# Will this change to a Trainium2 kernel pass its check?

The kernel runs 3 model parts in a row (bertb, ebf, cerebras) on the 8 cores of one Trainium2 chip. It is written with Tile and Bass and kept as a source tree under src/, which a build step joins into one file. The check builds it, runs it in the instruction-level simulator with the race detector on, and compares the outputs with a reference. The source before the change passes.

## The change

~~~diff
--- a/src/bertb/attention.py
+++ b/src/bertb/attention.py
@@ -1,6 +1,6 @@
 from src.bertb import qkv
 from src.bertb.config import HEADS, PARTS, T
-from src.common.attention import Group, Pipeline, Unit
+from src.common.attention_twice import Group, TwoPass
 from src.common.types import P
 def run(ctx):
     nc, mem = ctx.nc, ctx.mem
@@ -10,10 +10,9 @@
         mix = mem[f"b.mix{part}"]
         nc.gpsimd.memset(mix[64:, :, 1, :], 0.0)
         for head in range(HEADS):
-            units = [Unit(qT[:, head, start + i * P : start + (i + 1) * P], kT[:, head // 2, :]) for i in range(tiles)]
             base = head % 2 * 64
             out = mix[base : base + 64, :, head // 2, :].rearrange("p c (i u) -> p c i u", i=tiles)
-            groups.append(Group(units, [v[:, t, head, :] for t in range(T // P)], out, "(i c u) -> c i u", mix[:]))
-    pipe = Pipeline(ctx, "b", groups, qkv.values(ctx), P, T, ((0, 3), (3, 3)), 5, lambda u, c: ("dve", "act")[c])
-    pipe.run([qT[:], kT[:], v[:], ctx.consts.ident[:]])
+            values = [v[:, t, head, :] for t in range(T // P)]
+            groups.append(Group(qT[:, head, start : start + tiles * P], kT[:, head, :], 64 - base, values, out, "(i c u) -> c i u", mix[:]))
+    TwoPass(ctx, "b", groups, qkv.values(ctx), T).run([kT[:], v[:], ctx.consts.ident[:]], qT[:])
 
--- a/src/bertb/loads.py
+++ b/src/bertb/loads.py
@@ -11,13 +11,16 @@
             stream.load(tile, [(tile[:], part_rows(ctx, part).rearrange("(u h i) d -> h u i d", h=2, i=m)[h])])
             if h == 0 and part == "B":
                 weight(ctx, "b.wk", "bertb_w_k")
+                _columns(ctx)
+    for n in "qv":
+        weight(ctx, f"b.w{n}", f"bertb_w_{n}")
+    stream.load(mem["b.bv"], [repeated(mem["b.bv"], ins["bertb_b_v"])])
+def _columns(ctx):
+    ins = ctx.ins
     cols = ctx.share["b.cols"] = Columns(ctx, "b", {
         "q0": column(ins["bertb_b_q"][:P]), "q1": column(ins["bertb_b_q"][P:]),
         "k0": column(ins["bertb_b_k"][:P]), "k1": column(ins["bertb_b_k"][P:]), "up": spread(ins["bertb_b_up"])})
-    cols.load(ctx)
-    for n in "qv":
-        weight(ctx, f"b.w{n}", f"bertb_w_{n}")
-    stream.load(mem["b.bv"], [repeated(mem["b.bv"], ins["bertb_b_v"])])
+    ctx.stream.load(cols.raw, list(cols.loads()))
 def part_rows(ctx, part):
     x = ctx.ins["bertb_x"]
     return x[:A_TOKENS, :] if part == "A" else x[A_TOKENS:, :]
--- a/src/bertb/plan.py
+++ b/src/bertb/plan.py
@@ -11,12 +11,12 @@
         Buf("b.raw", (32,), "b.in", "b.qkv"),
         Buf("b.cols", (32,), "b.in", "b.up", F32),
         Buf("b.rows", (2, D), "b.in", "b.down", parts=1),
-        Buf("b.kT", (2, T), "b.qkv", "b.att"),
+        Buf("b.kT", (HEADS, T), "b.qkv", "b.att"),
         Buf("b.qT", (HEADS, T // 2), "b.qkv", "b.att"),
         Buf("b.v", (T // 128, HEADS, 128), "b.qkv", "b.att"),
-        *(Buf(f"b.p{i}", (T,), "b.att", "b.att") for i in range(4)),
         *(Buf(f"b.pT{i}", (T // 128, 384), "b.att", "b.att") for i in range(2)),
-        Buf("b.peak", (4,), "b.att", "b.att", F32),
+        Buf("b.part", (2, 3, 3), "b.att", "b.att", F32),
+        Buf("b.top", (2, 3), "b.att", "b.att"),
         *(Buf(f"b.{n}", (384,), "b.att", "b.att", F32, parts=64) for n in ("log", "inv")),
         Buf("b.wo", (8, D), "b.in", "b.mix"),
         Buf("b.wup", (KT, FF), "b.in", "b.up"),
--- a/src/bertb/qkv.py
+++ b/src/bertb/qkv.py
@@ -1,5 +1,5 @@
 import concourse.bass as bass
-from src.bertb.config import GROUP, KT, T
+from src.bertb.config import GROUP, HEADS, KT, T
 from src.common import evac
 from src.common.arena import Ring
 from src.common.attention import Values
@@ -10,9 +10,13 @@
 COLUMNS = ((0, "B", 0), (0, "A", 384), (1, "B", 640), (1, "A", 1024))
 HALF = T // 2
 def prepare(ctx):
-    ctx.nc.gpsimd.memset(ctx.mem["b.qT"][:], 0.0)
-    ctx.nc.gpsimd.memset(ctx.mem["b.kT"][64:, 1, :], 0.0)
-    ctx.nc.gpsimd.memset(ctx.mem["b.v"][:, :, :, 64:], 1.0)
+    nc, mem = ctx.nc, ctx.mem
+    nc.gpsimd.memset(mem["b.kT"][:], 0.0)
+    for head in range(HEADS):
+        row = 64 - head % 2 * 64
+        nc.gpsimd.memset(mem["b.kT"][row : row + 1, head, :], 1.0)
+    nc.gpsimd.memset(mem["b.qT"][:], 0.0)
+    nc.gpsimd.memset(mem["b.v"][:, :, :, 64:], 1.0)
 def run(ctx):
     mem, cols = ctx.mem, ctx.share["b.cols"]
     turns, acc = Ring(mem, (4, 5, 6, 7)), Ring(mem, (0, 1, 2, 3))
@@ -26,7 +30,9 @@
         n = tiles * P
         for slot, parts in ((0, P), (1, 64)):
             ps = _project(ctx, acc, "k", slot, parts, xT[:, :, start : start + n])
-            evac.add_bias(ctx.nc, "act", mem["b.kT"][:parts, slot, start : start + n], ps, cols.col(f"k{slot}", 0, parts))
+            for base in range(0, parts, 64):
+                out = mem["b.kT"][base : base + 64, 2 * slot + base // 64, start : start + n]
+                evac.add_bias(ctx.nc, "act", out, ps[base : base + 64], cols.col(f"k{slot}", 0, 64, base))
     own = HALF * (ctx.pid % 2)
     for start, n in ((384, 256), (0, 384)):
         for slot, parts in ((0, P), (1, 64)):
--- a/src/common/attention.py
+++ b/src/common/attention.py
@@ -1,7 +1,7 @@
 from dataclasses import dataclass
 from src.common import evac, softmax
 from src.common.matmul import accumulate, chunks
-from src.common.types import AF, ALU, BF16, P
+from src.common.types import BF16, P
 ENGINES = ("dve", "act")
 @dataclass
 class Unit:
@@ -167,10 +167,7 @@
     def _queue(self, engine):
         return self.nc.vector if engine == "dve" else self.nc.scalar
     def _value_copy(self, i):
-        out = self.values.out[i]
-        in_ = self._value_bank(i).rearrange("p t (h e) -> p t h e", h=out.shape[2])
-        self.nc.vector.wait_ge(self.sem["V"], i + 1)
-        self.nc.vector.tensor_tensor(out=out, in0=in_, in1=self.values.bias, op=ALU.add).then_inc(self.sem["B"], 1)
+        softmax.biased_values(self.nc, self.sem, i, self.values, self._value_bank(i))
     def _peak(self, u):
         nc, i = self.nc, u % 4
         nc.vector.wait_ge(self.sem["S"], u + 1)
@@ -195,19 +192,7 @@
             out = self.pT[g % 2][:, a : a + m, i * self.n : (i + 1) * self.n]
             evac.copy(self.nc, engine, out, self.t[:, :m, :]).then_inc(self.sem[engine], 1)
     def _invert(self, g):
-        nc, sem, width = self.nc, self.sem, len(self.groups[g].units) * self.n
-        nc.scalar.wait_ge(sem["A"], g + 1)
-        nc.scalar.activation(self.log[:64, :width], self.acc[64:, :width], AF.Ln).then_inc(sem["L"], 1)
-        nc.scalar.wait_ge(sem["L"], 2 * g + 1)
-        if g:
-            nc.scalar.wait_ge(sem["N"], g)
-        nc.scalar.activation(self.inv[:64, :width], self.log[:64, :width], AF.Exp, scale=-1.0).then_inc(sem["L"], 1)
+        softmax.invert_sums(self.nc, self.sem, g, self.acc, self.log, self.inv, len(self.groups[g].units) * self.n)
     def _normalize(self, g):
-        nc, group = self.nc, self.groups[g]
-        width = len(group.units) * self.n
-        nc.vector.wait_ge(self.sem["L"], 2 * g + 2)
-        left, right = group.order.split("->")
-        sizes = dict(zip(right.split(), group.out.shape[1:]))
-        in0, in1 = (ap[:64, :width].rearrange(f"p {left}-> p {right}", **sizes) for ap in (self.acc, self.inv))
-        nc.vector.tensor_tensor(out=group.out, in0=in0, in1=in1, op=ALU.mult).then_inc(self.sem["N"], 1)
+        softmax.scale_rows(self.nc, self.sem, g, self.groups[g], self.acc, self.inv, len(self.groups[g].units) * self.n)
 
--- /dev/null
+++ b/src/common/attention_twice.py
@@ -0,0 +1,182 @@
+from dataclasses import dataclass
+from src.common import softmax
+from src.common.matmul import accumulate, chunks
+from src.common.types import AF, ALU, AX, P
+@dataclass
+class Group:
+    q: object
+    k: object
+    row: int
+    v: list
+    out: object
+    order: str
+    tile: object
+    @property
+    def width(self):
+        return self.q.shape[1]
+    @property
+    def units(self):
+        return self.width // P
+class TwoPass:
+    RING = 3
+    SLOTS = ((3, 4), (5, 6))
+    def __init__(self, ctx, name, groups, values, keys):
+        self.ctx, self.nc, self.groups, self.values, self.keys = ctx, ctx.nc, groups, values, keys
+        mem, self.tiles = ctx.mem, keys // P
+        self.ring = [mem.bank(b, (P, 512)) for b in range(self.RING)]
+        self.slots = [mem.bank(a, (P, 1024)) for a, _ in self.SLOTS]
+        self.acc = mem.bank(7, (P, 512))
+        self.pT = [mem[f"{name}.pT{i}"] for i in range(2)]
+        self.part, self.top, self.log, self.inv = (mem[f"{name}.{n}"] for n in ("part", "top", "log", "inv"))
+        self.sem = {k: ctx.tc.alloc_semaphore(f"{name}_{k}") for k in "SMCXEALNVB"}
+        self.pieces = chunks(keys, 512)
+        self.entries = [e for g, x in enumerate(groups) for e in (*(("max", g, u, c) for u in range(x.units) for c in range(len(self.pieces))), ("row", g))]
+        self.entry = {e: n for n, e in enumerate(self.entries)}
+        self.steps = [(g, a, n) for g, x in enumerate(groups) for a, n in chunks(self.tiles, 1024 // (512 if x.width > 256 else 256))]
+        self.step = {(g, a): i for i, (g, a, _) in enumerate(self.steps)}
+    def run(self, reads, rows):
+        sem, groups = self.sem, len(self.groups)
+        done = {
+            (sem["S"], len(self.entries)): [*reads, self.top[:]], (sem["M"], len(self.entries)): [*(t[:] for t in self.ring), self.part[:]],
+            (sem["C"], groups): [], (sem["X"], len(self.steps)): [*reads, rows], (sem["E"], len(self.steps)): [t[:] for t in self.slots],
+            (sem["A"], groups): [*reads, *(t[:] for t in self.pT)], (sem["L"], 2 * groups): [self.log[:]],
+            (sem["N"], groups): [self.acc[:], self.inv[:]], (sem["V"], len(self.values.out)): self.values.reads,
+            (sem["B"], len(self.values.out)): self.values.reads}
+        for g, group in enumerate(self.groups):
+            done.setdefault((sem["N"], g + 1), []).append(group.tile)
+        with self.ctx.tc.tile_critical(name="attention_twice", done=done):
+            self._pe()
+            self._dve()
+            self._act()
+    def _first(self, g):
+        return [e for e in self.entries if e[1] == g and e[0] == "max"] if g < len(self.groups) else []
+    def _pe(self):
+        values = list(range(len(self.values.out)))
+        for n, e in enumerate(self._first(0)):
+            self._scores(e)
+            if n >= self.RING - 1 and values:
+                self._value(values.pop(0))
+        for i in values:
+            self._value(i)
+        self._row(0)
+        for g in range(len(self.groups)):
+            steps = [s for s in self.steps if s[0] == g]
+            ahead = self._first(g + 1)
+            share = -(-len(ahead) // max(1, len(steps) - 1))
+            for i, (_, a, n) in enumerate(steps):
+                self._second(g, a, n)
+                for e in ahead[i * share : (i + 1) * share]:
+                    self._scores(e)
+                if i:
+                    self._product(*steps[i - 1])
+            if g + 1 < len(self.groups):
+                self._row(g + 1)
+            self._product(*steps[-1])
+    def _dve(self):
+        values = list(range(len(self.values.out)))
+        for n, e in enumerate(self._first(0)):
+            self._peak(e)
+            if n >= self.RING - 1 and values:
+                self._value_copy(values.pop(0))
+        self._combine(0)
+        for i in values:
+            self._value_copy(i)
+        self._row_copy(0)
+        for g in range(len(self.groups)):
+            for e in self._first(g + 1):
+                self._peak(e)
+            if g + 1 < len(self.groups):
+                self._combine(g + 1)
+            if g:
+                self._normalize(g - 1)
+            if g + 1 < len(self.groups):
+                self._row_copy(g + 1)
+        self._normalize(len(self.groups) - 1)
+    def _act(self):
+        for g in range(len(self.groups)):
+            for i, s in enumerate([s for s in self.steps if s[0] == g]):
+                self._exp(*s)
+                if i == 0 and g:
+                    self._invert(g - 1)
+        self._invert(len(self.groups) - 1)
+    def _free(self, n):
+        if n >= self.RING:
+            self.nc.tensor.wait_ge(self.sem["M"], n - self.RING + 1)
+        return self.ring[n % self.RING]
+    def _scores(self, e):
+        _, g, u, c = e
+        n, (a, size), group = self.entry[e], self.pieces[c], self.groups[g]
+        out = self._free(n)[:, :size]
+        self.nc.tensor.matmul(out, lhsT=group.q[:, u * P : (u + 1) * P], rhs=group.k[:, a : a + size], start=True, stop=True).then_inc(self.sem["S"], 1)
+    def _peak(self, e):
+        _, g, u, c = e
+        n, size = self.entry[e], self.pieces[c][1]
+        self.nc.vector.wait_ge(self.sem["S"], n + 1)
+        out = self.part[:, g % 2, u, c : c + 1]
+        softmax.negative_peak(self.nc, out, self.ring[n % self.RING][:, :size]).then_inc(self.sem["M"], 1)
+    def _combine(self, g):
+        nc, units = self.nc, self.groups[g].units
+        nc.vector.wait_ge(self.sem["M"], self.entry["row", g])
+        nc.vector.tensor_reduce(out=self.top[:, g % 2, :units], in_=self.part[:, g % 2, :units, :], axis=AX.X, op=ALU.min).then_inc(self.sem["C"], 1)
+    def _row(self, g):
+        nc, group, n = self.nc, self.groups[g], self.entry["row", g]
+        out = self._free(n)
+        nc.tensor.wait_ge(self.sem["C"], g + 1)
+        for u in range(group.units):
+            mine = out[group.row : group.row + 1, u * P : (u + 1) * P]
+            last = nc.tensor.matmul(mine, lhsT=self.top[:, g % 2, u : u + 1], rhs=self.ctx.consts.ident[:], start=True, stop=True)
+        last.then_inc(self.sem["S"], 1)
+    def _row_copy(self, g):
+        nc, group, n = self.nc, self.groups[g], self.entry["row", g]
+        nc.vector.wait_ge(self.sem["S"], n + 1)
+        row = slice(group.row, group.row + 1)
+        nc.vector.tensor_copy(out=group.q[row, :], in_=self.ring[n % self.RING][row, : group.width]).then_inc(self.sem["M"], 1)
+    def _slot(self, g, a, n):
+        width = self.groups[g].width
+        part = 512 if width > 256 else 256
+        return self.slots[self.step[g, a] % 2][:, : n * part].rearrange("p (t w) -> p t w", w=part)[:, :, :width]
+    def _second(self, g, a, n):
+        nc, group, i = self.nc, self.groups[g], self.step[g, a]
+        if a == 0:
+            nc.tensor.wait_ge(self.sem["M"], self.entry["row", g] + 1)
+        if i >= 2:
+            nc.tensor.wait_ge(self.sem["E"], i - 1)
+        elif i == 0:
+            nc.tensor.wait_ge(self.sem["B"], len(self.values.out))
+        out = self._slot(g, a, n)
+        for t in range(n):
+            last = nc.tensor.matmul(out[:, t, :], lhsT=group.k[:, (a + t) * P : (a + t + 1) * P], rhs=group.q, start=True, stop=True)
+        last.then_inc(self.sem["X"], 1)
+    def _exp(self, g, a, n):
+        nc, i = self.nc, self.step[g, a]
+        nc.scalar.wait_ge(self.sem["X"], i + 1)
+        if a == 0 and g > 1:
+            nc.scalar.wait_ge(self.sem["A"], g - 1)
+        out = self.pT[g % 2][:, a : a + n, : self.groups[g].width]
+        nc.scalar.activation(out, self._slot(g, a, n), AF.Exp).then_inc(self.sem["E"], 1)
+    def _product(self, g, a, n):
+        nc, group = self.nc, self.groups[g]
+        nc.tensor.wait_ge(self.sem["E"], self.step[g, a] + 1)
+        if a == 0 and g:
+            nc.tensor.wait_ge(self.sem["N"], g)
+        for t in range(a, a + n):
+            last = nc.tensor.matmul(self.acc[:, : group.width], lhsT=group.v[t], rhs=self.pT[g % 2][:, t, : group.width], start=t == 0, stop=t == self.tiles - 1)
+        if a + n == self.tiles:
+            last.then_inc(self.sem["A"], 1)
+    def _invert(self, g):
+        softmax.invert_sums(self.nc, self.sem, g, self.acc, self.log, self.inv, self.groups[g].width)
+    def _normalize(self, g):
+        softmax.scale_rows(self.nc, self.sem, g, self.groups[g], self.acc, self.inv, self.groups[g].width)
+    def _value_bank(self, i):
+        _, tiles, heads, e = self.values.out[i].shape
+        bank = self.slots[i // 2 % 2][:, i % 2 * 512 : i % 2 * 512 + tiles * heads * e]
+        return bank.rearrange("p (t f) -> p t f", t=tiles)
+    def _value(self, i):
+        if i >= 4:
+            self.nc.tensor.wait_ge(self.sem["B"], i - 3)
+        for j, terms in enumerate(self.values.terms[i]):
+            last = accumulate(self.nc, self._value_bank(i)[:, j, :], terms)
+        last.then_inc(self.sem["V"], 1)
+    def _value_copy(self, i):
+        softmax.biased_values(self.nc, self.sem, i, self.values, self._value_bank(i))
+
--- a/src/common/params.py
+++ b/src/common/params.py
@@ -7,11 +7,14 @@
             self.at[key] = self.n
             self.n += v.shape[1] if len(v.shape) == 2 else v.shape[1] * v.shape[2]
         ctx.nc.gpsimd.memset(self.raw[:], 0.0)
-    def load(self, ctx):
+    def loads(self):
         for key, v in self.vectors.items():
             a, n = self.at[key], v.shape[1] if len(v.shape) == 2 else v.shape[1] * v.shape[2]
             out = self.raw[: v.shape[0], a : a + n]
-            ctx.nc.gpsimd.dma_start(out=out if len(v.shape) == 2 else out.rearrange("p (j m) -> p j m", m=v.shape[2]), in_=v)
+            yield (out if len(v.shape) == 2 else out.rearrange("p (j m) -> p j m", m=v.shape[2])), v
+    def load(self, ctx):
+        for out, in_ in self.loads():
+            ctx.nc.gpsimd.dma_start(out=out, in_=in_)
     def convert(self, ctx):
         ctx.nc.gpsimd.tensor_copy(out=self.cols[:, : self.n], in_=self.raw[:, : self.n])
     def col(self, key, m=0, parts=P, base=0):
--- a/src/common/softmax.py
+++ b/src/common/softmax.py
@@ -10,4 +10,22 @@
     return nc.vector.tensor_reduce(out=peak, in_=s, axis=AX.X, op=ALU.max, negate=True)
 def exp_rows(nc, p, s, peak, total=None):
     return nc.scalar.activation(p, s, AF.Exp, bias=peak, scale=1.0, accum_out=total)
+def biased_values(nc, sem, i, values, bank):
+    out = values.out[i]
+    nc.vector.wait_ge(sem["V"], i + 1)
+    in_ = bank.rearrange("p t (h e) -> p t h e", h=out.shape[2])
+    nc.vector.tensor_tensor(out=out, in0=in_, in1=values.bias, op=ALU.add).then_inc(sem["B"], 1)
+def invert_sums(nc, sem, g, acc, log, inv, width):
+    nc.scalar.wait_ge(sem["A"], g + 1)
+    nc.scalar.activation(log[:64, :width], acc[64:, :width], AF.Ln).then_inc(sem["L"], 1)
+    nc.scalar.wait_ge(sem["L"], 2 * g + 1)
+    if g:
+        nc.scalar.wait_ge(sem["N"], g)
+    nc.scalar.activation(inv[:64, :width], log[:64, :width], AF.Exp, scale=-1.0).then_inc(sem["L"], 1)
+def scale_rows(nc, sem, g, group, acc, inv, width):
+    nc.vector.wait_ge(sem["L"], 2 * g + 2)
+    left, right = group.order.split("->")
+    sizes = dict(zip(right.split(), group.out.shape[1:]))
+    in0, in1 = (ap[:64, :width].rearrange(f"p {left}-> p {right}", **sizes) for ap in (acc, inv))
+    nc.vector.tensor_tensor(out=group.out, in0=in0, in1=in1, op=ALU.mult).then_inc(sem["N"], 1)
 
~~~

## Review

The diff replaces the b attention pipeline with a two-pass form in src/common/attention_twice.py. Which buffers does the b plan place, and between which stages does each buffer live?

~~~text
$ cat -n src/bertb/plan.py | sed -n '1,39p'
1	from src.bertb.config import A, A_TOKENS, B, B_TOKENS, D, FF, GROUP, HEADS, KT, T
2	from src.common.arena import Buf
3	from src.common.types import F32
4	STAGES = ("b.in", "b.qkv", "b.att", "b.mix", "b.up", "b.down")
5	def buffers():
6	    out = [
7	        *(Buf(f"b.x{part}{half}", (m // 2, D), "b.in", "b.qkv") for half in range(2) for part, m in GROUP.items()),
8	        Buf("b.xT", (KT, T), "b.in", "b.att"),
9	        *(Buf(f"b.w{n}", (KT, HEADS * 64), "b.in", "b.att") for n in "qkv"),
10	        Buf("b.bv", (HEADS * 64,), "b.in", "b.att"),
11	        Buf("b.raw", (32,), "b.in", "b.qkv"),
12	        Buf("b.cols", (32,), "b.in", "b.up", F32),
13	        Buf("b.rows", (2, D), "b.in", "b.down", parts=1),
14	        Buf("b.kT", (2, T), "b.qkv", "b.att"),
15	        Buf("b.qT", (HEADS, T // 2), "b.qkv", "b.att"),
16	        Buf("b.v", (T // 128, HEADS, 128), "b.qkv", "b.att"),
17	        *(Buf(f"b.p{i}", (T,), "b.att", "b.att") for i in range(4)),
18	        *(Buf(f"b.pT{i}", (T // 128, 384), "b.att", "b.att") for i in range(2)),
19	        Buf("b.peak", (4,), "b.att", "b.att", F32),
20	        *(Buf(f"b.{n}", (384,), "b.att", "b.att", F32, parts=64) for n in ("log", "inv")),
21	        Buf("b.wo", (8, D), "b.in", "b.mix"),
22	        Buf("b.wup", (KT, FF), "b.in", "b.up"),
23	        Buf("b.wdown", (FF // 128, D), "b.in", "b.down"),
24	        Buf("b.hid", (FF // 128, A + B), "b.up", "b.down"),
25	        Buf("b.x1T", (KT, A + B), "b.mix", "b.up"),
26	        *(Buf(f"b.{n}", (D,), "b.in", "b.mix", parts=B) for n in ("ga", "ba")),
27	        *(Buf(f"b.{n}", (D,), "b.in", "b.down", parts=B) for n in ("gm", "bm")),
28	    ]
29	    for part, tokens, own in (("A", A_TOKENS, A), ("B", B_TOKENS, B)):
30	        out += [
31	            Buf(f"b.mix{part}", (8, 2, own // 2), "b.att", "b.mix"),
32	            Buf(f"b.got{part}", (2, 8, own // 2), "b.att", "b.mix"),
33	            Buf(f"b.own{part}", (D,), "b.in", "b.mix", parts=own),
34	            Buf(f"b.r{part}", (D,), "b.mix", "b.down", F32, parts=own),
35	            Buf(f"b.h{part}", (D,), "b.mix", "b.up", parts=own),
36	            Buf(f"b.y{part}", (D,), "b.down", "e.merge", parts=own),
37	            Buf(f"b.small{part}", (16,), "b.mix", "b.down", F32, parts=own),
38	        ]
39	    return out
~~~

The b plan lists the Buf entries. How does the arena turn the Buf entries into addresses, and what do bank and Ring return?

~~~text
$ cat -n src/common/arena.py | sed -n '1,73p'
1	from dataclasses import dataclass
2	from random import Random
3	from src.common.types import BF16, F32, P, size_of
4	SBUF_BYTES = 212_800
5	BANK_BYTES = 2048
6	TRIES = 400
7	BANKS = 8
8	@dataclass(frozen=True)
9	class Buf:
10	    name: str
11	    free: tuple
12	    first: str
13	    last: str
14	    dtype: object = BF16
15	    parts: int = P
16	    @property
17	    def nbytes(self):
18	        n = size_of(self.dtype)
19	        for f in self.free:
20	            n *= f
21	        return -(-n // 32) * 32
22	def assign(bufs, stages):
23	    at = {s: i for i, s in enumerate(stages)}
24	    spans = {b.name: (at[b.first], at[b.last]) for b in bufs}
25	    assert len(spans) == len(bufs) and all(a <= b for a, b in spans.values())
26	    order, dice, worst = sorted(bufs, key=lambda b: (-b.nbytes, b.name)), Random(1), None
27	    for _ in range(TRIES):
28	        offsets, worst = _place(order, spans)
29	        if worst is None:
30	            return offsets
31	        order.remove(worst)
32	        order.insert(dice.randrange(max(1, len(order) // 2)), worst)
33	    raise AssertionError(f"arena: {worst.name} ({worst.nbytes} B) does not fit in {worst.first}..{worst.last}")
34	def _place(order, spans):
35	    placed, offsets = [], {}
36	    for b in order:
37	        first, last = spans[b.name]
38	        spot = 0
39	        for low, high, a, z in sorted(placed):
40	            if a <= last and first <= z:
41	                if spot + b.nbytes <= low:
42	                    break
43	                spot = max(spot, high)
44	        if spot + b.nbytes > SBUF_BYTES:
45	            return None, b
46	        placed.append((spot, spot + b.nbytes, first, last))
47	        offsets[b.name] = spot
48	    return offsets, None
49	class Arena:
50	    def __init__(self, tc, stack, bufs, stages):
51	        self.offsets = assign(bufs, stages)
52	        self.bufs = {b.name: b for b in bufs}
53	        self.sbuf = stack.enter_context(tc.sbuf_pool(name="arena", bufs=1))
54	        self.psum = stack.enter_context(tc.psum_pool(name="banks", bufs=1))
55	        self.tiles, self.count = {}, 0
56	    def __getitem__(self, name):
57	        if name not in self.tiles:
58	            b = self.bufs[name]
59	            self.tiles[name] = self.sbuf.tile([b.parts, *b.free], b.dtype, name=name.replace(".", "_"), offset=self.offsets[name])
60	        return self.tiles[name]
61	    def fresh(self, name):
62	        self.tiles.pop(name, None)
63	        return self[name]
64	    def bank(self, first, shape, dtype=F32):
65	        self.count += 1
66	        return self.psum.tile(list(shape), dtype, name=f"bank{first}_{self.count}", offset=first * BANK_BYTES)
67	class Ring:
68	    def __init__(self, arena, slots):
69	        self.arena, self.slots, self.turn = arena, list(slots), 0
70	    def next(self, *shape, dtype=F32):
71	        slot = self.slots[self.turn % len(self.slots)]
72	        self.turn += 1
73	        return self.arena.fresh(slot) if isinstance(slot, str) else self.arena.bank(slot, shape, dtype)
~~~

The diff refactors src/common/attention.py and replaces its use in src/bertb/attention.py. How do the engine bodies of the old Pipeline order banks, copies and normalisation?

~~~text
$ cat -n src/common/attention.py | sed -n '81,160p'
81	        for piece in self.plan.get(count, ()):
82	            self._product(*piece)
83	    def _dve(self):
84	        ahead, count, pairs = len(self.s), len(self.units), len(self.values.out)
85	        fills = iter(range(pairs))
86	        for u in range(ahead + 1):
87	            self._peak(u)
88	            for i in (next(fills, None), *((next(fills, None),) if u == ahead - 1 else ())):
89	                if i is not None:
90	                    self._value_copy(i)
91	        for i in fills:
92	            self._value_copy(i)
93	        for u in range(count + 1):
94	            if u < count:
95	                self._copies(u, "dve")
96	            if u + ahead + 1 < count:
97	                self._peak(u + ahead + 1)
98	            for g in self._ended(u - 1, count):
99	                self._normalize(g)
100	    def _act(self):
101	        count = len(self.units)
102	        for u in range(2):
103	            self._exp(u)
104	        for u in range(count + 1):
105	            if u + 2 < count:
106	                self._exp(u + 2)
107	            for g in self._ended(u - 1, count):
108	                self._invert(g)
109	            if u < count:
110	                self._copies(u, "act")
111	    def _ended(self, step, count):
112	        tiles = self.keys // P
113	        return [g for s, pieces in self.plan.items() for g, first, n in pieces if first + n == tiles and min(s, count - 1) == step]
114	    def _scores(self, u):
115	        unit, ahead = self.units[u], len(self.s)
116	        if u >= ahead:
117	            self.nc.tensor.wait_ge(self.sem["E"], u - ahead + 1)
118	        softmax.scores(self.nc, self.s[u % ahead], unit.q, unit.k, self.keys, unit.extra).then_inc(self.sem["S"], 1)
119	    def _value(self, i):
120	        if i > 1:
121	            self.nc.tensor.wait_ge(self.sem["B"], i - 1)
122	        for j, terms in enumerate(self.values.terms[i]):
123	            last = accumulate(self.nc, self._value_bank(i)[:, j, :], terms)
124	        last.then_inc(self.sem["V"], 1)
125	    def _value_bank(self, i):
126	        _, tiles, heads, e = self.values.out[i].shape
127	        return (self.turned, self.acc)[i % 2][:, : tiles * heads * e].rearrange("p (t f) -> p t f", t=tiles)
128	    def _transposes(self, u, c):
129	        nc, (a, m) = self.nc, self.pieces[c]
130	        before = (u, c - 1) if c else (u - 1, len(self.pieces) - 1)
131	        if before in self.copied:
132	            e, n = self.copied[before]
133	            nc.tensor.wait_ge(self.sem[e], n)
134	        else:
135	            nc.tensor.wait_ge(self.sem["B"], len(self.values.out))
136	        nc.tensor.wait_ge(self.sem["E"], u + 1)
137	        p = self.p[u % len(self.p)]
138	        for j in range(m):
139	            last = nc.tensor.transpose(self.t[:, j, :], p[:, (a + j) * P : (a + j + 1) * P], self.ctx.consts.ident[: self.n, : self.n])
140	        last.then_inc(self.sem["T"], 1)
141	    def _products(self):
142	        plan, tiles = {}, self.keys // P
143	        for g, group in enumerate(self.groups):
144	            start = self.starts[g + 1]
145	            steps = max(1, len(self.groups[g + 1].units) - 1) if g + 1 < len(self.groups) else 1
146	            for i, (a, n) in enumerate(chunks(tiles, -(-tiles // steps))):
147	                plan.setdefault(start + i, []).append((g, a, n))
148	        return plan
149	    def _product(self, g, first, count):
150	        nc, group, tiles = self.nc, self.groups[g], self.keys // P
151	        width = len(group.units) * self.n
152	        if first == 0:
153	            for e in ENGINES:
154	                n = max((n for (u, _), (f, n) in self.copied.items() if f == e and u < self.starts[g + 1]), default=0)
155	                if n:
156	                    nc.tensor.wait_ge(self.sem[e], n)
157	            if g:
158	                nc.tensor.wait_ge(self.sem["N"], g)
159	            else:
160	                nc.tensor.wait_ge(self.sem["B"], len(self.values.out))
~~~

The sizes HEADS, T, GROUP, KT and the tile counts are needed for the banks and offsets. What does src/bertb/config.py set?

~~~text
$ grep -rnE . src/bertb/config.py
1:T, D, FF = 1280, 768, 3072
2:HEADS, HD = 3, 64
3:KT = D // 128
4:A_TOKENS, B_TOKENS = 512, 768
5:A, B = 64, 96
6:GROUP = {"A": 4, "B": 6}
7:PARTS = (("A", 384, 2), ("B", 0, 3))
8:SHARD = ("core_a", "core_b")
9:def shard_spec():
10:    by_head = (None, SHARD)
11:    spec = {f"bertb_w_{n}": by_head for n in "qkv"}
12:    spec |= {f"bertb_b_{n}": (SHARD,) for n in "qkv"}
13:    return spec
~~~

The old attention body of b must be known beside the diff. What are the starts, tiles, parts and values in src/bertb/attention.py?

~~~text
$ grep -rnE . src/bertb/attention.py
1:from src.bertb import qkv
2:from src.bertb.config import HEADS, PARTS, T
3:from src.common.attention import Group, Pipeline, Unit
4:from src.common.types import P
5:def run(ctx):
6:    nc, mem = ctx.nc, ctx.mem
7:    qT, kT, v = mem["b.qT"], mem["b.kT"], mem["b.v"]
8:    groups = []
9:    for part, start, tiles in PARTS:
10:        mix = mem[f"b.mix{part}"]
11:        nc.gpsimd.memset(mix[64:, :, 1, :], 0.0)
12:        for head in range(HEADS):
13:            units = [Unit(qT[:, head, start + i * P : start + (i + 1) * P], kT[:, head // 2, :]) for i in range(tiles)]
14:            base = head % 2 * 64
15:            out = mix[base : base + 64, :, head // 2, :].rearrange("p c (i u) -> p c i u", i=tiles)
16:            groups.append(Group(units, [v[:, t, head, :] for t in range(T // P)], out, "(i c u) -> c i u", mix[:]))
17:    pipe = Pipeline(ctx, "b", groups, qkv.values(ctx), P, T, ((0, 3), (3, 3)), 5, lambda u, c: ("dve", "act")[c])
18:    pipe.run([qT[:], kT[:], v[:], ctx.consts.ident[:]])
~~~

attention.py lines 9-18 with config line 7 give groups 0-2 two tiles, groups 3-5 three. Hazards: PE waiting on N inside group 3 while DVE peaks wait on S; arena growth from b.kT; single-row matmul output at partition 64; bias columns on the stream queue; reuse of ring, slots, part, top, pT, qT. How do chunks and accumulate split?

~~~text
$ grep -rnE . src/common/matmul.py
1:def accumulate(nc, out, terms):
2:    terms = list(terms)
3:    for i, (lhsT, rhs) in enumerate(terms):
4:        last = nc.tensor.matmul(out, lhsT=lhsT, rhs=rhs, start=i == 0, stop=i == len(terms) - 1)
5:    return last
6:def chunks(n, step):
7:    return [(a, min(step, n - a)) for a in range(0, n, step)]
~~~

chunks cuts 10 key tiles by 2 into five steps and 1280 keys by 512 into three pieces. The new TwoPass, like the old Pipeline, runs its three engine bodies inside one tile_critical with a done table. Where do the docs define tile_critical and the order that it keeps?

~~~text
$ grep -rnE 'tile_critical|active_crit_inst' docs
(library or docs, not printed)
~~~

The plan and arena lines place every Buf by lifetime stage. The arena hazard needs every buffer alive in b.in to b.att, and the e and c plans may begin some there. Which Buf lines in src/ begin in a b stage?

~~~text
$ grep -rnE 'Buf\(.*"b\.(in|qkv|att|mix)"|def buffers|STAGES =|first, last' src
src/ebf/plan.py:4:STAGES = ("e.x", "e.in", "e.qkv", "e.att", "e.conv", "e.mix", "e.merge", "e.up", "e.down")
src/ebf/plan.py:5:def buffers():
src/ebf/plan.py:8:        Buf("e.raw", (112,), "b.in", "b.mix"),
src/ebf/plan.py:9:        Buf("e.cols", (112,), "b.in", "e.down", F32),
src/ebf/plan.py:10:        Buf("t.raw", (120,), "b.in", "b.mix"),
src/ebf/plan.py:11:        Buf("t.cols", (120,), "b.in", "b.up", F32),
src/ebf/plan.py:13:        Buf("e.flip", (TILE,), "b.in", "e.att"),
src/ebf/plan.py:14:        Buf("e.mask", (WIN + 8 * OWN,), "b.in", "e.merge"),
src/ebf/plan.py:15:        Buf("e.bias", (HEADS, TILES, T), "b.mix", "e.att", parts=TILE),
src/ebf/plan.py:16:        *(Buf(f"e.w{n}", (KT, HEADS * 64), "b.mix", "e.att") for n in "qkv"),
src/ebf/plan.py:17:        Buf("e.rows", (2, D), "b.in", "e.down", parts=1),
src/ebf/plan.py:18:        Buf("e.bv", (HEADS * 64,), "b.in", "e.att"),
src/ebf/plan.py:19:        Buf("e.win1", (KT, GATE), "b.att", "e.in"),
src/ebf/plan.py:20:        Buf("e.win0", (KT, GATE), "b.mix", "e.in"),
src/schedule.py:10:STAGES = (*b_plan.STAGES, *e_plan.STAGES, *c_plan.STAGES)
src/schedule.py:11:def buffers():
src/common/arena.py:37:        first, last = spans[b.name]
src/common/arena.py:46:        placed.append((spot, spot + b.nbytes, first, last))
src/common/consts.py:3:def buffers(first, last):
src/common/consts.py:4:    return [Buf("k.ident", (P,), first, last), Buf("k.ones", (P,), first, last),
src/common/consts.py:5:            Buf("k.eps", (1,), first, last, F32), Buf("k.zeros", (4,), first, last)]
src/cerebras/plan.py:4:STAGES = ("c.x", "c.qkv", "c.att", "c.proj", "c.norm", "c.up", "c.down", "c.out")
src/cerebras/plan.py:5:def buffers():
src/cerebras/plan.py:11:        Buf("c.raw", (64,), "b.in", "b.mix"),
src/cerebras/plan.py:12:        Buf("c.cols", (64,), "b.in", "c.up", F32),
src/cerebras/plan.py:14:        Buf("c.rows", (2, COLS), "b.in", "c.out", parts=1),
src/bertb/plan.py:4:STAGES = ("b.in", "b.qkv", "b.att", "b.mix", "b.up", "b.down")
src/bertb/plan.py:5:def buffers():
src/bertb/plan.py:7:        *(Buf(f"b.x{part}{half}", (m // 2, D), "b.in", "b.qkv") for half in range(2) for part, m in GROUP.items()),
src/bertb/plan.py:8:        Buf("b.xT", (KT, T), "b.in", "b.att"),
src/bertb/plan.py:9:        *(Buf(f"b.w{n}", (KT, HEADS * 64), "b.in", "b.att") for n in "qkv"),
src/bertb/plan.py:10:        Buf("b.bv", (HEADS * 64,), "b.in", "b.att"),
src/bertb/plan.py:11:        Buf("b.raw", (32,), "b.in", "b.qkv"),
src/bertb/plan.py:12:        Buf("b.cols", (32,), "b.in", "b.up", F32),
src/bertb/plan.py:13:        Buf("b.rows", (2, D), "b.in", "b.down", parts=1),
src/bertb/plan.py:14:        Buf("b.kT", (2, T), "b.qkv", "b.att"),
src/bertb/plan.py:15:        Buf("b.qT", (HEADS, T // 2), "b.qkv", "b.att"),
src/bertb/plan.py:16:        Buf("b.v", (T // 128, HEADS, 128), "b.qkv", "b.att"),
src/bertb/plan.py:17:        *(Buf(f"b.p{i}", (T,), "b.att", "b.att") for i in range(4)),
src/bertb/plan.py:18:        *(Buf(f"b.pT{i}", (T // 128, 384), "b.att", "b.att") for i in range(2)),
(54 lines in all)
~~~

The Buf lines were cut off at 40. The grep for tile_critical pointed to docs/trainium-docs/programming-models/02-tile.md, lines 118-140. Does a section keep each engine's traced order, and what does done demand?

~~~text
$ cat -n docs/trainium-docs/programming-models/02-tile.md | sed -n '112,172p'
(library or docs, not printed)
~~~

Tile inserts no waits among a section's own instructions, and the new module waits on N inside the product of group 3. Does the TensorE engine page say that each engine executes its own stream in sequence and that a wait holds what follows?

~~~text
$ grep -rnE '(in sequence|sequentially|FIFO|head-of-line|in-order|own instruction|own program counter|strictly)' docs/trainium-docs/engines/01-tensor-engine.md
(library or docs, not printed)
~~~

The engine page showed that matmuls keep strict order on PE, whose queue may still pull weight loads ahead, and that DVE and ACT are strict FIFO; a pending wait then likely holds later instructions. The N wait in group 3 fires on the lines read. Left likely rather than proven is arena packing; the one-row output and the stream's column loads stay open. Does the check stop on this cycle?

## Verdict

1. The change replaces Pipeline by TwoPass: PE interleaves second-pass steps, next-group scores and products; DVE takes every peak of group g+1, then _combine(g+1), then _normalize(g-1).
2. Before, _dve (attention.py 93-99) alternated _copies, one _peak and any due _normalize.
3. PARTS (config.py 7) gives groups 0-2 two tiles, groups 3-5 three. chunks (matmul.py 6-7) gives 3 key pieces and, at width 384, ten tiles by two: 5 steps. Group 3: ahead = 3*3 = 9, share = ceil(9/4) = 3.
4. At i=1 PE has issued 6 of group 4's 9 scores, then _product(3, 0) waits N >= 3. The third N comes from _normalize(2), behind all 9 peaks and _combine(4) on DVE. Peak 7 waits on S for a score that PE issues at i=2, behind that product. Both engines wait for ever. Groups 1 and 2 escape: 3 steps, shares 3 and 5, all 6 or 9 scores issued by i=1.
5. Tile inserts no waits among the body's own instructions; matmuls and DVE are strict FIFO.
6. Ring waits (M), slots (E, B), part and top (M, C) and pT (A) close on the diff's lines. Arena: b.kT adds 2560 bytes, the four b.p buffers free 10240 in b.att; packing likely fits. One-row output and streamed columns stay open.

Forecast: deadlock.

## The check

~~~text
tile_stack_bertb_ebf_cerebras.py: 45 modules, 1682 lines
E   concourse.bass_interp.DeadlockException: Deadlock detected!
Core 1 deadlocked waiting for Sem120 (b_N), sem=2 is_ge 3 in I-6139
Core 1 deadlocked waiting for Sem144 (PE_88), sem=132 is_ge 168 in I-5575
Core 1 deadlocked waiting for Sem116 (b_X), sem=11 is_ge 12 in I-1034
Core 1 deadlocked waiting for Sem120 (b_N), sem=2 is_ge 3 in I-738
Core 1 deadlocked waiting for Sem113 (b_S), sem=37 is_ge 38 in I-956
(cores stuck: [0, 1, 2, 3, 4, 5, 6, 7]; every core's waits and its program are in check.log)
1 failed
~~~

## Finding the cause

The check stopped on the forecast cycle: core 1 holds b_N at 2 against 3, b_S at 37 against 38 and b_X at 11 against 12. Which lines of check.log name these instructions?

~~~text
$ grep -rnE 'I-(738|956|1034|6139|5575)\b' check.log
18: Core 1 deadlocked waiting for Sem120 (b_N), sem=2 is_ge 3 in instruction I-6139
19: Core 1 deadlocked waiting for Sem144 (PE_88), sem=132 is_ge 168 in instruction I-5575
20: Core 1 deadlocked waiting for Sem116 (b_X), sem=11 is_ge 12 in instruction I-1034
21: Core 1 deadlocked waiting for Sem120 (b_N), sem=2 is_ge 3 in instruction I-738
22: Core 1 deadlocked waiting for Sem113 (b_S), sem=37 is_ge 38 in instruction I-956
352: Core 4 deadlocked waiting for Sem120 (b_N), sem=2 is_ge 3 in instruction I-6139
353: Core 4 deadlocked waiting for Sem144 (PE_88), sem=132 is_ge 168 in instruction I-5575
354: Core 4 deadlocked waiting for Sem116 (b_X), sem=11 is_ge 12 in instruction I-1034
355: Core 4 deadlocked waiting for Sem120 (b_N), sem=2 is_ge 3 in instruction I-738
356: Core 4 deadlocked waiting for Sem113 (b_S), sem=37 is_ge 38 in instruction I-956
658: Core 6 deadlocked waiting for Sem120 (b_N), sem=2 is_ge 3 in instruction I-6139
659: Core 6 deadlocked waiting for Sem144 (PE_88), sem=132 is_ge 168 in instruction I-5575
660: Core 6 deadlocked waiting for Sem116 (b_X), sem=11 is_ge 12 in instruction I-1034
661: Core 6 deadlocked waiting for Sem120 (b_N), sem=2 is_ge 3 in instruction I-738
662: Core 6 deadlocked waiting for Sem113 (b_S), sem=37 is_ge 38 in instruction I-956
1582: Core 5 deadlocked waiting for Sem120 (b_N), sem=2 is_ge 3 in instruction I-6139
1583: Core 5 deadlocked waiting for Sem144 (PE_88), sem=132 is_ge 168 in instruction I-5575
1584: Core 5 deadlocked waiting for Sem116 (b_X), sem=11 is_ge 12 in instruction I-1034
1585: Core 5 deadlocked waiting for Sem120 (b_N), sem=2 is_ge 3 in instruction I-738
1586: Core 5 deadlocked waiting for Sem113 (b_S), sem=37 is_ge 38 in instruction I-956
1655: Core 7 deadlocked waiting for Sem120 (b_N), sem=2 is_ge 3 in instruction I-6139
1656: Core 7 deadlocked waiting for Sem144 (PE_88), sem=132 is_ge 168 in instruction I-5575
1657: Core 7 deadlocked waiting for Sem116 (b_X), sem=11 is_ge 12 in instruction I-1034
1658: Core 7 deadlocked waiting for Sem120 (b_N), sem=2 is_ge 3 in instruction I-738
(80 lines in all)
~~~

In which order do _pe and _dve of src/common/attention_twice.py issue scores, products, peaks and normalisation?

~~~text
$ cat -n src/common/attention_twice.py | sed -n '54,112p'
54	        values = list(range(len(self.values.out)))
55	        for n, e in enumerate(self._first(0)):
56	            self._scores(e)
57	            if n >= self.RING - 1 and values:
58	                self._value(values.pop(0))
59	        for i in values:
60	            self._value(i)
61	        self._row(0)
62	        for g in range(len(self.groups)):
63	            steps = [s for s in self.steps if s[0] == g]
64	            ahead = self._first(g + 1)
65	            share = -(-len(ahead) // max(1, len(steps) - 1))
66	            for i, (_, a, n) in enumerate(steps):
67	                self._second(g, a, n)
68	                for e in ahead[i * share : (i + 1) * share]:
69	                    self._scores(e)
70	                if i:
71	                    self._product(*steps[i - 1])
72	            if g + 1 < len(self.groups):
73	                self._row(g + 1)
74	            self._product(*steps[-1])
75	    def _dve(self):
76	        values = list(range(len(self.values.out)))
77	        for n, e in enumerate(self._first(0)):
78	            self._peak(e)
79	            if n >= self.RING - 1 and values:
80	                self._value_copy(values.pop(0))
81	        self._combine(0)
82	        for i in values:
83	            self._value_copy(i)
84	        self._row_copy(0)
85	        for g in range(len(self.groups)):
86	            for e in self._first(g + 1):
87	                self._peak(e)
88	            if g + 1 < len(self.groups):
89	                self._combine(g + 1)
90	            if g:
91	                self._normalize(g - 1)
92	            if g + 1 < len(self.groups):
93	                self._row_copy(g + 1)
94	        self._normalize(len(self.groups) - 1)
95	    def _act(self):
96	        for g in range(len(self.groups)):
97	            for i, s in enumerate([s for s in self.steps if s[0] == g]):
98	                self._exp(*s)
99	                if i == 0 and g:
100	                    self._invert(g - 1)
101	        self._invert(len(self.groups) - 1)
102	    def _free(self, n):
103	        if n >= self.RING:
104	            self.nc.tensor.wait_ge(self.sem["M"], n - self.RING + 1)
105	        return self.ring[n % self.RING]
106	    def _scores(self, e):
107	        _, g, u, c = e
108	        n, (a, size), group = self.entry[e], self.pieces[c], self.groups[g]
109	        out = self._free(n)[:, :size]
110	        self.nc.tensor.matmul(out, lhsT=group.q[:, u * P : (u + 1) * P], rhs=group.k[:, a : a + size], start=True, stop=True).then_inc(self.sem["S"], 1)
111	    def _peak(self, e):
112	        _, g, u, c = e
~~~

The log names I-738, a PE product into bank 7 that waits b_N >= 3, I-956, a DVE peak that waits b_S >= 38, and I-1034, an ACT exponential that waits b_X >= 12; lines 66-71 and 85-91 give the order. Does normalising after the first three peaks free the cycle?

The run stops with b_N at 2 against 3, b_S at 37 against 38 and b_X at 11 against 12. In src/common/attention_twice.py, _pe (lines 66-71) runs group 3 in five steps with share 3, so at i=1 it has issued 6 of group 4's 9 scores: S = 3*7 + 10 + 6 = 37. Line 71 then issues _product(3, 0), which waits for N >= 3. The third increment of N comes from _normalize(2), which _dve places at lines 90-91, behind all 9 peaks of group 4 and _combine(4). The seventh peak waits for S >= 38, a score that PE issues at i=2, behind the product. ACT waits for the step of i=2, X = 9 + 2 + 1 = 12. The change's order in lines 86-91 sets it off.

~~~diff
--- a/src/common/attention_twice.py
+++ b/src/common/attention_twice.py
@@ -83,12 +83,15 @@
             self._value_copy(i)
         self._row_copy(0)
         for g in range(len(self.groups)):
-            for e in self._first(g + 1):
+            ahead = self._first(g + 1)
+            for e in ahead[: self.RING]:
+                self._peak(e)
+            if g:
+                self._normalize(g - 1)
+            for e in ahead[self.RING :]:
                 self._peak(e)
             if g + 1 < len(self.groups):
                 self._combine(g + 1)
-            if g:
-                self._normalize(g - 1)
             if g + 1 < len(self.groups):
                 self._row_copy(g + 1)
         self._normalize(len(self.groups) - 1)
~~~

The check likely passes. Each group with a successor issues at least three scores at i=0 (shares 3 and 5), before its first product, so the three peaks and _normalize(g-1) can complete and N reaches g. The last group has no peaks ahead and normalises at once.

~~~text
tile_stack_bertb_ebf_cerebras.py: 45 modules, 1685 lines
Relative error of output 0 in the simulator: 2.595e-03
Relative error of output 1 in the simulator: 4.676e-03
Relative error of output 2 in the simulator: 5.336e-03
1 passed
~~~

The fix was run again with one part left out at a time (lines of the changed kernel):
- src/common/attention_twice.py:86: needed; without it: E   concourse._compat.FailWithoutRetryException: tile_critical(done=...) section critical_504_attention_twice (traced at src/common/attention_twice.py:47): no instruction of the body reads or writes b
- src/common/attention_twice.py:90: needed; without it: E   AssertionError: tile_critical(done=...) (traced at src/common/attention_twice.py:47): the body adds 11 to Sem120 (b_N), but done= lists 6

## Why

In src/common/attention_twice.py, PE issued six of group 4's nine scores, then came to _product(3, 0), which waited for b_N >= 3. On DVE the third b_N increment, in _normalize(2), stood behind all nine peaks of group 4 and _combine(4). The seventh peak waited for b_S >= 38, from a score placed on PE after that product. The run stopped with b_N at 2 and b_S at 37. Moving _normalize(g - 1) to just after the first three peaks, with nothing else moved, made the check pass.

To carry away: the run failed where the normalisation that a PE product awaited stood on DVE behind a peak whose score came on PE after that product; it passed where the scores of all peaks ahead of that normalisation came on PE before the product.

Read before the verdict: src/bertb/plan.py:1-39, src/common/arena.py:1-73, src/common/attention.py:81-160, docs/trainium-docs/programming-models/02-tile.md:112-172.
